# Will this change to a Trainium2 kernel pass its check?

The kernel runs 4 model parts in a row (moonenc, mixerb, ret350, qwenmoe) on the 8 cores of one Trainium2 chip. It is written with Tile and Bass and kept as a source tree under src/, which a build step joins into one file. The check builds it, runs it in the instruction-level simulator with the race detector on, and compares the outputs with a reference. The source before the change passes.

## The change

~~~diff
--- a/src/qwenmoe/norm.py
+++ b/src/qwenmoe/norm.py
@@ -3,14 +3,16 @@
 from src.common.tokens import BLOCK
 from src.qwenmoe.config import EPS, KC, ROWS, WIDTH, Y
 def emit(k):
-    nc, sq, r, mine = k.nc, k.buf("qw.sq"), k.buf("qw.r"), k.buf("qw.hTm")
+    nc, sq, r, n = k.nc, k.buf("qw.sq"), k.buf("qw.r"), KC // 2
     x = k.buf("y2T")[:, :, 0:ROWS]
     nc.vector.tensor_tensor(sq[:], x, x, op=ALU.mult)
     rms_columns(k, r[:], sq[:], 0, 6, EPS)
     pairs = lambda v: v.rearrange("p c (h a) -> p c h a", h=2)
-    spread = r[:].rearrange("p (h a) -> p h a", h=2).unsqueeze(1).to_broadcast([128, KC, 2, 16])
-    nc.vector.tensor_tensor(mine[:].rearrange("p c (a h) -> p c h a", h=2), pairs(x), spread, op=ALU.mult)
-    k.exchange.gather(k.buf("qw.hT")[:].rearrange("p r c t -> p r (c t)"), mine[:].rearrange("p c t -> p (c t)"), "R p f -> S p R f")
+    spread = r[:].rearrange("p (h a) -> p h a", h=2).unsqueeze(1).to_broadcast([128, n, 2, 16])
+    for i in range(2):
+        mine = k.buf(f"qw.hTm{i}")
+        nc.vector.tensor_tensor(mine[:].rearrange("p c (a h) -> p c h a", h=2), pairs(x[:, n * i : n * (i + 1), :]), spread, op=ALU.mult)
+        k.exchange.gather(k.buf(f"qw.hT{i}")[:].rearrange("p r c t -> p r (c t)"), mine[:].rearrange("p c t -> p (c t)"), "R p f -> S p R f")
     k.warm(18, 7)
 def residual(k):
     nc, x2 = k.nc, k.buf("qw.x2")
--- a/src/qwenmoe/plan.py
+++ b/src/qwenmoe/plan.py
@@ -17,8 +17,8 @@
         Buf("qw.mask", (128, 128), BF16, "rt.mlp", "qw.attn"),
         Buf("qw.sq", (128, KC, ROWS), BF16, "qw.norm", "qw.norm"),
         Buf("qw.r", (128, ROWS), F32, "qw.norm", "qw.norm"),
-        Buf("qw.hTm", (128, KC, ROWS), BF16, "qw.norm", "qw.qkv"),
-        Buf("qw.hT", (128, CORES, KC, ROWS), BF16, "rt.core", "qw.qkv"),
+        *(Buf(f"qw.hTm{i}", (128, KC // 2, ROWS), BF16, "qw.norm", "qw.qkv") for i in range(2)),
+        *(Buf(f"qw.hT{i}", (128, CORES, KC // 2, ROWS), BF16, "rt.core", "qw.qkv") for i in range(2)),
         Buf("qw.hV", (128, KC, TOKENS), BF16, "qw.qkv", "qw.qkv"),
         Buf("qw.x2", (ROWS, WIDTH), BF16, "qw.qkv", "qw.attn"),
         Buf("qw.xcols", (128, BLOCKS, COLS), BF16, "rt.core", "qw.out"),
--- a/src/qwenmoe/qkv.py
+++ b/src/qwenmoe/qkv.py
@@ -4,21 +4,24 @@
 from src.common.rope import turn
 from src.qwenmoe.config import COLS, HEAD, HEADS, KC, TOKENS
 def emit(k):
-    nc, hT, w = k.nc, k.buf("qw.hT"), k.buf("qw.w")
-    for j, n in ((1, "k"), (0, "q")):
-        ps = k.bank(j, (128, 2, TOKENS), F32)
-        for s in range(2):
-            for c in range(KC):
-                for h in range(HEADS):
-                    at = COLS * j + HEAD * h + 64 * s
-                    done = nc.tensor.matmul(ps[64 * h : 64 * (h + 1), s, :], lhsT=w[:, c, at : at + 64], rhs=hT[:, :, c, :], start=c == 0, stop=c == KC - 1, skip_group_check=True)
-        if j == 1:
-            k.stream.gate(done)
-        tables, bias = k.buf("qw.turns")[:, 1 - j], vectors.columns(k, "qwenmoe_b_" + n)
-        out, work = k.buf(f"qw.{n}T"), k.buf("qw.work")
-        turn(nc, (out[:, 0], out[:, 1]), (ps[:, 0], ps[:, 1]), tables[:, 0], tables[:, 1], [work[:, i] for i in range(4)], [bias[:, i : i + 1] for i in range(2)])
+    nc, w, n = k.nc, k.buf("qw.w"), KC // 2
+    hT = [k.buf(f"qw.hT{i}") for i in range(2)]
+    banks = {j: [k.bank(b + s, (128, TOKENS), F32) for s in range(2)] for j, b in ((1, 0), (0, 4))}
+    for part in range(2):
+        for j, ps in banks.items():
+            for s in range(2):
+                for c in range(n * part, n * (part + 1)):
+                    for h in range(HEADS):
+                        at = COLS * j + HEAD * h + 64 * s
+                        done = nc.tensor.matmul(ps[s][64 * h : 64 * (h + 1)], lhsT=w[:, c, at : at + 64], rhs=hT[part][:, :, c % n, :], start=c == 0, stop=c == KC - 1, skip_group_check=True)
+    k.stream.gate(done)
+    for j, name in ((1, "k"), (0, "q")):
+        tables, bias, ps = k.buf("qw.turns")[:, 1 - j], vectors.columns(k, "qwenmoe_b_" + name), banks[j]
+        out, work = k.buf(f"qw.{name}T"), k.buf("qw.work")
+        turn(nc, (out[:, 0], out[:, 1]), (ps[0][:], ps[1][:]), tables[:, 0], tables[:, 1], [work[:, i] for i in range(4)], [bias[:, i : i + 1] for i in range(2)])
     hV = k.buf("qw.hV")
-    nc.scalar.copy(hV[:].rearrange("p c (r t) -> p r c t", r=CORES), hT[:])
+    for part in range(2):
+        nc.scalar.copy(hV[:, n * part : n * (part + 1)].rearrange("p c (r t) -> p r c t", r=CORES), hT[part][:])
     ps, cols = k.bank(2, (128, 2, COLS), F32), slice(2 * COLS, 3 * COLS)
     for i in range(2):
         accumulate(nc, ps[:, i, :], [(hV[:, c, 128 * i : 128 * (i + 1)], w[:, c, cols]) for c in range(KC)])
--- a/src/schedule.py
+++ b/src/schedule.py
@@ -62,7 +62,7 @@
     out["mx.chan"] = [lambda: channel_mlp.emit(k)]
     out["rt.norm"] = [lambda: ret_norm.emit(k), ret_fold]
     out["rt.qkvg"] = [lambda: qkvg.emit(k), lambda: tokens_first(k, k.buf("y1")[:], k.buf("y1T")[:], 6, nc.scalar.copy)]
-    out["rt.core"] = [lambda: retention.emit(k), lambda: send(1), lambda: meet("qw.hT", "qw.xcols", "qw.mixall0", "qw.mixall1", "qw.yall", also=[every[2]], more=1)]
+    out["rt.core"] = [lambda: retention.emit(k), lambda: send(1), lambda: meet("qw.hT0", "qw.hT1", "qw.xcols", "qw.mixall0", "qw.mixall1", "qw.yall", also=[every[2]], more=1)]
     out["rt.out"] = [lambda: gate.emit(k), lambda: ret_out.emit(k)]
     out["rt.mlp"] = [ret_mlp_and_fold]
     out["qw.norm"] = [lambda: store(0, 0, 5), lambda: store(1, 0, 5), lambda: qwen_norm.emit(k)]
~~~

## Review

The diff splits qw.hT into qw.hT0 and qw.hT1 and uses k.bank with numbers 0, 1, 4 and 5, k.exchange.gather twice and meet with one more name. Where are bank, gather, meet and the stream gate defined in src/, and who else calls bank?

~~~text
$ grep -rnE 'def bank|def gather|def meet|def gate|\.bank\(|hT|def buf|class Buf' src
src/qwenmoe/norm.py:6:    nc, sq, r, mine = k.nc, k.buf("qw.sq"), k.buf("qw.r"), k.buf("qw.hTm")
src/qwenmoe/norm.py:13:    k.exchange.gather(k.buf("qw.hT")[:].rearrange("p r c t -> p r (c t)"), mine[:].rearrange("p c t -> p (c t)"), "R p f -> S p R f")
src/qwenmoe/start.py:6:        ps = k.bank(7, (128, 2, 128), BF16)
src/qwenmoe/plan.py:9:def bufs():
src/qwenmoe/plan.py:20:        Buf("qw.hTm", (128, KC, ROWS), BF16, "qw.norm", "qw.qkv"),
src/qwenmoe/plan.py:21:        Buf("qw.hT", (128, CORES, KC, ROWS), BF16, "rt.core", "qw.qkv"),
src/qwenmoe/attention.py:13:        self.scores = [k.bank(b, (128, TOKENS), F32) for b in (2, 3, 4, 7)]
src/qwenmoe/attention.py:14:        self.flat, self.out = ([k.bank(b + h, s, d) for h in range(HEADS)] for b, s, d in ((5, (128, 3, 128), BF16), (0, (128, TOKENS), F32)))
src/qwenmoe/out_proj.py:9:    ps = [k.bank(2 + u, (128, COLS), F32) for u in range(BLOCKS)]
src/qwenmoe/qkv.py:7:    nc, hT, w = k.nc, k.buf("qw.hT"), k.buf("qw.w")
src/qwenmoe/qkv.py:9:        ps = k.bank(j, (128, 2, TOKENS), F32)
src/qwenmoe/qkv.py:14:                    done = nc.tensor.matmul(ps[64 * h : 64 * (h + 1), s, :], lhsT=w[:, c, at : at + 64], rhs=hT[:, :, c, :], start=c == 0, stop=c == KC - 1, skip_group_check=True)
src/qwenmoe/qkv.py:21:    nc.scalar.copy(hV[:].rearrange("p c (r t) -> p r c t", r=CORES), hT[:])
src/qwenmoe/qkv.py:22:    ps, cols = k.bank(2, (128, 2, COLS), F32), slice(2 * COLS, 3 * COLS)
src/mixerb/channel_mlp.py:8:    hT, up, down, hidT = k.buf("mx.hT"), k.buf("mx.wup"), k.buf("mx.wdown"), k.buf("mx.hidT")
src/mixerb/channel_mlp.py:9:    pairs = lambda m: [(up[:, c, 128 * m : 128 * (m + 1)], hT[:, c, :]) for c in range(KC)]
src/mixerb/channel_mlp.py:10:    ps = k.bank(4, (128, CC, ROWS), F32)
src/mixerb/channel_mlp.py:11:    mlp.emit(k, mlp.Mlp(hT, up, pairs, hidT, down, ps, mlp.transposed(down, hidT, ps), vectors.columns(k, "mixerb_b_c0up"), k.buf("mx.wide")))
src/mixerb/plan.py:11:def bufs():
src/mixerb/plan.py:31:        Buf("mx.hT", (128, KC, ROWS), BF16, "mx.cnorm", "mx.chan"),
src/mixerb/channel_norm.py:10:    x, hn, hT, xT = k.buf("mx.x"), k.buf("mx.hn"), k.buf("mx.hT"), k.buf("mx.xT")
src/mixerb/channel_norm.py:15:    px = k.bank(6, (128, CC, ROWS), F32)
src/mixerb/channel_norm.py:18:    ps = k.bank(7, (128, KC, ROWS), BF16)
src/mixerb/channel_norm.py:20:    gained(nc, hT[:], ps[:], k.buf("mx.gc")[:], k.buf("mx.bc")[:])
src/mixerb/token_mix.py:11:    ps = k.bank(0, (128, TC, PER_CORE), F32)
src/mixerb/token_mix.py:21:        ps = k.bank(1 + g, (ROWS, 4, PER_CORE), F32)
src/schedule.py:60:    out["mx.tok"] = [lambda: token_mix.emit(k), lambda: send(0), lambda: meet("rt.hT0", "rt.hT1", "rt.sgall", "rt.statsall", "rt.mixall", also=[every[1]])]
src/schedule.py:65:    out["rt.core"] = [lambda: retention.emit(k), lambda: send(1), lambda: meet("qw.hT", "qw.xcols", "qw.mixall0", "qw.mixall1", "qw.yall", also=[every[2]], more=1)]
src/ret350/norm.py:14:        mine = k.buf(f"rt.hTm{i}")
src/ret350/norm.py:17:        k.exchange.gather(k.buf(f"rt.hT{i}")[:].rearrange(flat, a=16), mine[:].rearrange("p a c u -> p (a c u)"), "R p f -> S p R f")
src/ret350/start.py:6:        ps = k.bank(7 - i, (128, 4, 128), BF16)
src/ret350/mlp.py:8:    xT, sq, xg, r, hT, hidT, w = (k.buf("rt." + n) for n in ("xT", "sq2", "xg", "r", "hT2", "hidT", "wup"))
src/ret350/mlp.py:16:    nc.vector.tensor_tensor(hT[:], xg[:], r[:].unsqueeze(1).to_broadcast(shape), op=ALU.mult)
src/ret350/mlp.py:17:    ps = k.bank(4, shape, F32)
src/ret350/mlp.py:18:    pairs = lambda m: [(w[:, c, 128 * m : 128 * (m + 1)], hT[:, c, :]) for c in range(KC)]
src/ret350/mlp.py:20:    mlp.emit(k, mlp.Mlp(hT, w, pairs, hidT, down, ps, mlp.transposed(down, hidT, ps)))
src/ret350/gate.py:16:        ps = k.bank(4 + h, (128, 4, ROWS), F32)
src/ret350/plan.py:16:def bufs():
src/ret350/plan.py:29:        *(Buf(f"rt.hTm{i}", (128, 16, YC // 2, BLOCKS), BF16, "rt.norm", "rt.qkvg") for i in range(2)),
src/ret350/plan.py:30:        *(Buf(f"rt.hT{i}", (128, CORES * 16, YC // 2, BLOCKS), BF16, "mx.tok", "rt.qkvg") for i in range(2)),
(83 lines in all)
~~~

The definitions did not show within the 40 printed lines, but src/schedule.py:65 calls meet in phase rt.core and attention.py:13-14 takes banks 2, 3, 4 and 7 and, one per head, banks from 5 and from 0 on. How does src/schedule.py build meet and the phases around the changed call?

~~~text
$ cat -n src/schedule.py | sed -n '1,80p'
1	from src.common import consts, rank0, vectors
2	from src.common.arena import Arena, Buf
3	from src.common.base import BF16, CORES, ENGINE
4	from src.common.fold import fold
5	from src.common.kernel import LOG_EXP, Kernel
6	from src.common.stream import Group, Stream
7	from src.common.transposes import tokens_first
8	from src.mixerb import channel_mlp, channel_norm, norm, plan as mixer_plan, start as mixer_start, token_mix
9	from src.moonenc import attention, mlp, out_proj, plan as moon_plan, qkv, start as moon_start
10	from src.qwenmoe import attention as qwen_attention, norm as qwen_norm, out_proj as qwen_out, plan as qwen_plan, qkv as qwen_qkv, start as qwen_start
11	from src.ret350 import gate, mlp as ret_mlp, norm as ret_norm, out_proj as ret_out, plan as ret_plan, qkvg, retention, start as ret_start
12	STAGES = ["setup", *moon_plan.STAGES, *mixer_plan.STAGES, *ret_plan.STAGES, *qwen_plan.STAGES, "end"]
13	SHARDS = ret_plan.SHARDS | qwen_plan.SHARDS
14	ORDERED = {ENGINE.PE, ENGINE.Activation, ENGINE.DVE, ENGINE.Pool, ENGINE.SP}
15	def all_bufs():
16	    hand = [
17	        Buf("y0", (80, 416), BF16, "mx.norm", "mx.tok"),
18	        Buf("y1T", (128, 6, 80), BF16, "mx.chan", "rt.out"),
19	        Buf("y1", (80, 768), BF16, "rt.qkvg", "rt.core"),
20	        Buf("y2T", (128, 8, 64), BF16, "rt.mlp", "qw.qkv"),
21	        Buf("y2", (64, 1024), BF16, "qw.qkv", "qw.qkv"),
22	    ]
23	    shared = consts.bufs("setup", "end") + vectors.bufs("m0.attn", "qw.attn") + hand
24	    return shared + moon_plan.bufs() + mixer_plan.bufs() + ret_plan.bufs() + qwen_plan.bufs()
25	def steps(k, ins, outs):
26	    nc = k.nc
27	    every = [nc.dram_tensor(f"y{i}all", [CORES, rows, n], BF16)[:, :, :] for i, (rows, n) in enumerate(((80, 416), (80, 768), (64, 1024)))]
28	    meet = lambda *names, also=(), more=0: k.exchange.meet([*(k.buf(n)[:] for n in names), *also], len(names) + len(also) + more)
29	    send = lambda i: rank0.send(k, every[i], k.buf(f"y{i}")[:], every[i])
30	    store = lambda i, first, blocks: rank0.store_rows(k, outs[i], every[i], first, blocks)
31	    def setup():
32	        k.table(LOG_EXP)
33	        moon_start.load_rows(k)
34	        consts.make(k)
35	        meet("m0.all", "m0.mix")
36	        moon_start.pads(k)
37	    def late_setup():
38	        vectors.make(k, 5)
39	        ret_start.tables(k)
40	        k.warm(18, 5)
41	    def ret_fold():
42	        fold(k, k.buf("rt.w"), k.buf("rt.raw"), vectors.columns(k, "ret350_g_a"), 6, 2, [k.buf("rt.fold")[:]])
43	    def ret_mlp_and_fold():
44	        ps = ret_mlp.emit(k)
45	        qwen_start.mask(k)
46	        work = [k.buf("qw.fold")[:, i] for i in range(2)]
47	        fold(k, k.buf("qw.w"), k.buf("qw.raw"), vectors.columns(k, "qwenmoe_g_a"), 8, 8, work, alone=4)
48	        ret_mlp.finish(k, ps)
49	        qwen_start.tables(k)
50	    out = {"setup": [setup]}
51	    for i in range(2):
52	        for s, f in (("qkv", qkv.emit), ("attn", attention.emit), ("out", out_proj.emit), ("mlp", mlp.emit)):
53	            out[f"m{i}.{s}"] = [lambda f=f, i=i: f(k, i)]
54	    out["m0.qkv"] += [lambda: k.warm(16, 5), lambda: moon_start.tables(k), lambda: ret_start.gaps(k), lambda: consts.make_late(k)]
55	    out["m0.attn"] += [lambda: meet("m1.all", "m1.mix")]
56	    out["m1.qkv"] += [lambda: mixer_start.load_rows(k), lambda: k.warm(16, 5)]
57	    out["m1.attn"] += [lambda: ret_start.fade(k), lambda: meet("mx.hch", "mx.tmall", also=[every[0]])]
58	    out["m1.out"] += [lambda: mixer_start.reorder(k)]
59	    out["mx.norm"] = [lambda: norm.emit(k), late_setup]
60	    out["mx.tok"] = [lambda: token_mix.emit(k), lambda: send(0), lambda: meet("rt.hT0", "rt.hT1", "rt.sgall", "rt.statsall", "rt.mixall", also=[every[1]])]
61	    out["mx.cnorm"] = [lambda: channel_norm.emit(k)]
62	    out["mx.chan"] = [lambda: channel_mlp.emit(k)]
63	    out["rt.norm"] = [lambda: ret_norm.emit(k), ret_fold]
64	    out["rt.qkvg"] = [lambda: qkvg.emit(k), lambda: tokens_first(k, k.buf("y1")[:], k.buf("y1T")[:], 6, nc.scalar.copy)]
65	    out["rt.core"] = [lambda: retention.emit(k), lambda: send(1), lambda: meet("qw.hT", "qw.xcols", "qw.mixall0", "qw.mixall1", "qw.yall", also=[every[2]], more=1)]
66	    out["rt.out"] = [lambda: gate.emit(k), lambda: ret_out.emit(k)]
67	    out["rt.mlp"] = [ret_mlp_and_fold]
68	    out["qw.norm"] = [lambda: store(0, 0, 5), lambda: store(1, 0, 5), lambda: qwen_norm.emit(k)]
69	    out["qw.qkv"] = [lambda: tokens_first(k, k.buf("y2")[:], k.buf("y2T")[:], 3, nc.scalar.copy), lambda: send(2), lambda: qwen_qkv.emit(k), lambda: qwen_norm.residual(k)]
70	    out["qw.attn"] = [lambda: store(2, 128, 4), lambda: qwen_attention.emit(k)]
71	    out["qw.out"] = [lambda: qwen_out.emit(k), lambda: qwen_out.store(k)]
72	    return out
73	def run(tc, stack, ins, outs):
74	    arena = Arena(tc, stack, all_bufs(), STAGES)
75	    groups = moon_plan.groups(ins) + [Group("m0.attn", vectors.loads(ins))] + mixer_plan.groups(ins) + ret_plan.groups(ins, qwen_plan.groups(ins))
76	    k = Kernel(tc, ins, outs, arena, Stream(tc, arena, groups))
77	    todo = steps(k, ins, outs)
78	    stack.enter_context(tc.manual_schedule(engines=ORDERED))
79	    for stage in STAGES:
80	        arena.enter(stage)
~~~

Schedule lines 27-30 and 65 show that meet takes a count from its names, and 69 puts tokens_first with argument 3 and send(2) ahead of the q and k products. Which src/common files define the exchange, bank, gate and warm that these lines call?

~~~text
$ grep -rnE '^ *(def|class) ' src/common
src/common/tokens.py:6:def block_rows(m):
src/common/tokens.py:8:def own_rows(src, pid, first_token=0, blocks=BLOCKS):
src/common/tokens.py:11:def every_row(src, m, first_token=0):
src/common/rank0.py:7:def route(arm):
src/common/rank0.py:11:def send(k, slots, mine, every, own=True):
src/common/rank0.py:23:def on_rank0(k, engines, emit):
src/common/rank0.py:27:def store_rows(k, out, every, first_token, blocks):
src/common/rank0.py:28:    def emit():
src/common/base.py:9:def nbytes(dtype) -> int:
src/common/arena.py:8:class Buf:
src/common/arena.py:15:    def size(self):
src/common/arena.py:20:def solve(bufs, stages):
src/common/arena.py:34:class Arena:
src/common/arena.py:35:    def __init__(self, tc, stack, bufs, stages):
src/common/arena.py:44:    def enter(self, stage):
src/common/arena.py:46:    def get(self, name):
src/common/arena.py:53:    def bank(self, first, shape, dtype):
src/common/stream.py:9:class Load:
src/common/stream.py:14:def pieces(dst, src, size):
src/common/stream.py:26:def chunks(buf, src, part=slice(None), piece=PIECE):
src/common/stream.py:29:class Group:
src/common/stream.py:32:class Stream:
src/common/stream.py:33:    def __init__(self, tc, arena, groups):
src/common/stream.py:38:    def gate(self, ins):
src/common/stream.py:40:    def pump(self, stage):
src/common/stream.py:44:    def start(self, loads):
src/common/mlp.py:5:class Mlp:
src/common/mlp.py:15:def emit(k, m):
src/common/mlp.py:41:def _group(nc, out, pairs):
src/common/mlp.py:45:def _light(nc, m, g, part, ps, fed, summed, lit):
src/common/mlp.py:57:def transposed(w, hidT, out):
src/common/mlp.py:58:    def group(c):
src/common/mlp.py:62:def down(k, ps, hidT, w):
src/common/signals.py:1:class Signals:
src/common/signals.py:2:    def __init__(self, tc):
src/common/signals.py:4:    def __call__(self, names):
src/common/consts.py:4:def bufs(first, last):
src/common/consts.py:13:def identity(nc, out):
src/common/consts.py:16:def make(k):
src/common/consts.py:22:def make_late(k):
(71 lines in all)
~~~

Schedule line 74 hands all tiles and stages to Arena from src/common/arena.py, imported at line 2. How does Arena place tiles such as qw.hT?

~~~text
$ cat -n src/common/arena.py | sed -n '1,80p'
1	from dataclasses import dataclass
2	from src.common.base import PSUM, nbytes
3	SBUF_BYTES = 205 * 1024
4	BANK_BYTES = 2048
5	BANKS = 8
6	ALIGN = 64
7	@dataclass(frozen=True)
8	class Buf:
9	    name: str
10	    shape: tuple
11	    dtype: object
12	    first: str
13	    last: str
14	    @property
15	    def size(self):
16	        n = nbytes(self.dtype)
17	        for d in self.shape[1:]:
18	            n *= d
19	        return -(-n // ALIGN) * ALIGN
20	def solve(bufs, stages):
21	    at = {s: i for i, s in enumerate(stages)}
22	    placed, offsets = [], {}
23	    for b in sorted(bufs, key=lambda b: (-b.size, at[b.first])):
24	        assert b.name not in offsets and at[b.first] <= at[b.last], b
25	        taken = sorted((o, o + p.size) for o, p in placed if at[p.first] <= at[b.last] and at[b.first] <= at[p.last])
26	        offset = 0
27	        for low, high in taken:
28	            if offset + b.size <= low:
29	                break
30	            offset = max(offset, high)
31	        placed.append((offset, b))
32	        offsets[b.name] = offset
33	    return offsets, max(o + p.size for o, p in placed)
34	class Arena:
35	    def __init__(self, tc, stack, bufs, stages):
36	        self.bufs = {b.name: b for b in bufs}
37	        self.stages = stages
38	        self.offsets, self.used = solve(bufs, stages)
39	        assert self.used <= SBUF_BYTES, f"the plan needs {self.used} of {SBUF_BYTES} bytes"
40	        self.sbuf = stack.enter_context(tc.tile_pool(name="arena", bufs=1))
41	        self.psum = stack.enter_context(tc.tile_pool(name="banks", bufs=1, space=PSUM))
42	        self.stage = stages[0]
43	        self.live, self.count = {}, 0
44	    def enter(self, stage):
45	        self.stage = stage
46	    def get(self, name):
47	        b, at = self.bufs[name], self.stages.index
48	        assert at(b.first) <= at(self.stage) <= at(b.last), f"{name} used in {self.stage}, planned {b.first}..{b.last}"
49	        if name not in self.live:
50	            tag = name.replace(".", "_")
51	            self.live[name] = self.sbuf.tile(list(b.shape), b.dtype, name=tag, tag=tag, offset=self.offsets[name])
52	        return self.live[name]
53	    def bank(self, first, shape, dtype):
54	        self.count += 1
55	        tag = f"bank{first}_{self.count}"
56	        return self.psum.tile(list(shape), dtype, name=tag, tag=tag, offset=first * BANK_BYTES)
~~~

Arena lines 20-33 place tiles first-fit by descending size over stage ranges, and 53-56 place a bank at 2048 bytes times its number in a new tile. Neither the helpers of the exchange nor all of k have shown. In which src lines do exchange, Signals, gather, meet, and warm appear?

~~~text
$ grep -rnE 'exchange|Exchange|Signals|signals|gather|def warm|def tokens_first|def rms_columns|def columns|def turn|def accumulate|psum|class Kernel' src
src/qwenmoe/norm.py:13:    k.exchange.gather(k.buf("qw.hT")[:].rearrange("p r c t -> p r (c t)"), mine[:].rearrange("p c t -> p (c t)"), "R p f -> S p R f")
src/qwenmoe/norm.py:19:    k.exchange.scatter(k.buf("qw.xcols")[:], x2[:], "R (u a) (S c) -> S (R a) u c", a=BLOCK)
src/qwenmoe/attention.py:49:    def turn(self, h):
src/qwenmoe/attention.py:75:        k.exchange.gather(k.buf(f"qw.mixall{h}")[:], a.mixT[h][:], "R p t -> S p R t")
src/mixerb/norm.py:19:    k.exchange.scatter(k.buf("mx.hch")[:], h16[:], "R (m a) (S c) -> S (R a) m c", a=BLOCK)
src/mixerb/token_mix.py:25:    k.exchange.scatter(k.buf("mx.tmall")[:], tm[:], "R p S c -> S p R c")
src/schedule.py:28:    meet = lambda *names, also=(), more=0: k.exchange.meet([*(k.buf(n)[:] for n in names), *also], len(names) + len(also) + more)
src/schedule.py:85:    k.exchange.leave()
src/ret350/norm.py:17:        k.exchange.gather(k.buf(f"rt.hT{i}")[:].rearrange(flat, a=16), mine[:].rearrange("p a c u -> p (a c u)"), "R p f -> S p R f")
src/ret350/retention.py:37:    k.exchange.scatter(k.buf("rt.statsall")[:], stats[:], "R (S a) u c -> S (u a) R c")
src/ret350/retention.py:38:    k.exchange.scatter(k.buf("rt.mixall")[:], mix[:], "R (S a) u c -> S (u a) R c")
src/ret350/qkvg.py:25:    k.exchange.scatter(k.buf("rt.sgall")[:], sg[:], "R (S a) u c -> S (u a) R c")
src/common/rank0.py:12:    cc, arrived = k.exchange.cc, k.exchange.free.pop(0)
src/common/arena.py:41:        self.psum = stack.enter_context(tc.tile_pool(name="banks", bufs=1, space=PSUM))
src/common/arena.py:56:        return self.psum.tile(list(shape), dtype, name=tag, tag=tag, offset=first * BANK_BYTES)
src/common/stream.py:54:            self.tc.add_manual_dep(section, self.held_by.ins.name, info, reason="weights wait for the exchange")
src/common/signals.py:1:class Signals:
src/common/rope.py:7:def turn_pairs(nc, out, x, cos2, sin2, work):
src/common/rope.py:13:def turn(nc, out, x, cos, sin, work, bias=None):
src/common/transposes.py:10:def tokens_first(k, out, yT, bank, copy):
src/common/vectors.py:30:def columns(k, name):
src/common/matmul.py:1:def accumulate(nc, out, pairs, first=True, last=True):
src/common/exchange.py:2:class Exchange:
src/common/exchange.py:18:    def gather(self, out, src, pattern, **sizes):
src/common/norms.py:20:def rms_columns(k, r, squares, twice, bank, eps):
src/common/kernel.py:2:from src.common.exchange import Exchange
src/common/kernel.py:3:from src.common.signals import Signals
src/common/kernel.py:5:class Kernel:
src/common/kernel.py:10:        self.exchange, self.signal = Exchange(tc), Signals(tc)
src/common/kernel.py:17:    def warm(self, n, bank):
src/moonenc/attention.py:33:    def turn(self, j):
src/moonenc/attention.py:76:    k.exchange.scatter(k.buf(p + "mix")[:], mine[:], "R (S a) m e -> S (m a) R e", a=BLOCK)
src/moonenc/qkv.py:14:    k.exchange.scatter(k.buf(p + "all")[:].rearrange("p m j e -> p m (j e)"), qkv[:].rearrange("t h j e -> t (h j e)"), "R (m a) (S f) -> S (R a) m f", a=BLOCK)
~~~

Plan lines 17-24 in the diff declare the tiles that now split, and Arena line 25 decides their neighbours by stage. Which shapes, stages, shards and groups does src/qwenmoe/plan.py give, and what runs through qw.norm and qw.qkv?

~~~text
$ cat -n src/qwenmoe/plan.py | sed -n '1,60p'
1	from src.common.arena import Buf
2	from src.common.base import BF16, CORES, F32
3	from src.common.stream import Group, Load
4	from src.qwenmoe.config import BLOCKS, COLS, HEADS, KC, OC, ROWS, TOKENS, WIDTH, Y
5	STAGES = ["qw.norm", "qw.qkv", "qw.attn", "qw.out"]
6	SHARD = ("core_a", "core_b", "hbm")
7	SHARDS = {f"qwenmoe_w_{n}": (None, SHARD) for n in "qkvo"} | {f"qwenmoe_b_{n}": (SHARD,) for n in "qkv"}
8	LOAD, FOLD, OUT = "rt.norm", "rt.mlp", "qw.qkv"
9	def bufs():
10	    return [
11	        Buf("qw.raw", (128, 2 * KC, 3 * COLS), BF16, LOAD, FOLD),
12	        Buf("qw.fold", (128, 2, 3 * COLS), F32, FOLD, FOLD),
13	        Buf("qw.w", (128, KC, 3 * COLS), BF16, FOLD, "qw.qkv"),
14	        Buf("qw.wo", (128, OC, COLS), BF16, OUT, "qw.out"),
15	        Buf("qw.tables", (128, 2, 2, 64), BF16, LOAD, "rt.mlp"),
16	        Buf("qw.turns", (128, 2, 2, TOKENS), F32, "rt.mlp", "qw.qkv"),
17	        Buf("qw.mask", (128, 128), BF16, "rt.mlp", "qw.attn"),
18	        Buf("qw.sq", (128, KC, ROWS), BF16, "qw.norm", "qw.norm"),
19	        Buf("qw.r", (128, ROWS), F32, "qw.norm", "qw.norm"),
20	        Buf("qw.hTm", (128, KC, ROWS), BF16, "qw.norm", "qw.qkv"),
21	        Buf("qw.hT", (128, CORES, KC, ROWS), BF16, "rt.core", "qw.qkv"),
22	        Buf("qw.hV", (128, KC, TOKENS), BF16, "qw.qkv", "qw.qkv"),
23	        Buf("qw.x2", (ROWS, WIDTH), BF16, "qw.qkv", "qw.attn"),
24	        Buf("qw.xcols", (128, BLOCKS, COLS), BF16, "rt.core", "qw.out"),
25	        Buf("qw.work", (128, 4, TOKENS), F32, "qw.qkv", "qw.qkv"),
26	        Buf("qw.qT", (128, 2, TOKENS), BF16, "qw.qkv", "qw.attn"),
27	        Buf("qw.kT", (128, 2, TOKENS), BF16, "qw.qkv", "qw.attn"),
28	        Buf("qw.v", (128, 2, COLS), BF16, "qw.qkv", "qw.attn"),
29	        Buf("qw.max", (128, HEADS, 2), F32, "qw.attn", "qw.attn"),
30	        Buf("qw.sum", (128, HEADS, 2), F32, "qw.attn", "qw.attn"),
31	        Buf("qw.p", (128, HEADS, 2, TOKENS), BF16, "qw.attn", "qw.attn"),
32	        Buf("qw.pT", (128, HEADS, 3, 128), BF16, "qw.attn", "qw.attn"),
33	        *(Buf(f"qw.mixT{h}", (128, TOKENS), BF16, "qw.attn", "qw.out") for h in range(HEADS)),
34	        *(Buf(f"qw.mixall{h}", (128, CORES, TOKENS), BF16, "rt.core", "qw.out") for h in range(HEADS)),
35	        Buf("qw.y", (128, BLOCKS, COLS), BF16, "qw.out", "qw.out"),
36	        Buf("qw.yall", (128, BLOCKS, CORES * COLS), BF16, "rt.core", "end"),
37	    ]
38	def groups(ins):
39	    g = lambda name: ins["qwenmoe_" + name]
40	    whole = (slice(None),)
41	    rows = lambda w: w.rearrange("(c p) n -> p c n", p=128)
42	    cols = lambda j: (slice(None), slice(None), slice(COLS * j, COLS * (j + 1)))
43	    small = [Load("qw.tables", (slice(None), i), rows(g(n))) for i, n in enumerate(("cos", "sin"))]
44	    return [
45	        Group(LOAD, small),
46	        Group(LOAD, [Load("qw.raw", cols(j), rows(g("w_" + n))) for j, n in enumerate("qkv")]),
47	        Group(OUT, [Load("qw.wo", whole, rows(g("w_o")))]),
48	    ]
~~~

The plan gives qw.hT as 128 x CORES x KC x ROWS in BF16 from rt.core to qw.qkv, and the grep put the class Exchange at src/common/exchange.py:2 with gather at 18. How many semaphores and counts does it assign per call and per meeting, and who waits on arrivals?

~~~text
$ cat -n src/common/exchange.py | sed -n '1,80p'
1	from src.common.base import ALL_CORES
2	class Exchange:
3	    def __init__(self, tc):
4	        self.tc, self.block = tc, None
5	    def meet(self, outs, sems):
6	        self.leave()
7	        self.block = self.tc.collective(replica_groups=ALL_CORES, shared_outs=list(outs), sems=sems)
8	        self.cc = self.block.__enter__()
9	        self.free = list(self.cc.sems)
10	    def leave(self):
11	        if self.block is not None:
12	            self.block.__exit__(None, None, None)
13	            self.block = None
14	    def _send(self, out, src, sizes, **pattern):
15	        arrived = self.free.pop(0)
16	        inc = self.cc.remote_dma_broadcast_einops(out, src, remote_sem=arrived, sizes=sizes, **pattern)
17	        self.cc.wait_inc(arrived, inc, acquire=[out])
18	    def gather(self, out, src, pattern, **sizes):
19	        self._send(out, src, sizes, repeat=pattern)
20	    def scatter(self, out, src, pattern, **sizes):
21	        self._send(out, src, sizes, rearrange=pattern)
~~~

The grep put Kernel at src/common/kernel.py:5 with warm at line 17, and the changed norm still calls warm(18, 7) before the products. What do warm, bank and buf do, and can warm collide with banks 0, 1, 4 or 5?

~~~text
$ cat -n src/common/kernel.py | sed -n '1,60p'
1	from src.common.base import BF16, F32
2	from src.common.exchange import Exchange
3	from src.common.signals import Signals
4	LOG_EXP, GELU = "natural_log_exp_and_others", "gelu_apprx_tanh_and_others"
5	class Kernel:
6	    def __init__(self, tc, ins, outs, arena, stream):
7	        self.tc, self.nc = tc, tc.nc
8	        self.ins, self.outs = ins, outs
9	        self.arena, self.stream = arena, stream
10	        self.exchange, self.signal = Exchange(tc), Signals(tc)
11	    def buf(self, name):
12	        return self.arena.get(name)
13	    def bank(self, first, shape, dtype):
14	        return self.arena.bank(first, shape, dtype)
15	    def table(self, name):
16	        self.nc.scalar.preload_act_table_set(name)
17	    def warm(self, n, bank):
18	        zeros, ps = self.buf("zeros"), self.bank(bank, (128, 512), F32)
19	        for _ in range(n):
20	            self.nc.tensor.matmul(ps[:], lhsT=zeros[:, 0:128], rhs=zeros[:], start=True, stop=True)
~~~

Arena line 56 makes the byte range of a bank depend on its shape, and the plan shapes other than CORES come from src/qwenmoe/config.py, which the diff imports. What values do the names TOKENS, KC, ROWS, HEAD, COLS and HEADS have?

~~~text
$ grep -rnE '^(KC|TOKENS|ROWS|COLS|HEAD|HEADS|CORES|BLOCK|BLOCKS|Y|YC|WIDTH)\b.*=|^[A-Z, ]+ = ' src
src/qwenmoe/config.py:1:TOKENS, ROWS, BLOCKS = 256, 32, 2
src/qwenmoe/config.py:2:WIDTH, Y = 2048, 1024
src/qwenmoe/config.py:3:HEADS, HEAD = 2, 128
src/qwenmoe/config.py:4:COLS = HEADS * HEAD
src/qwenmoe/config.py:5:KC = 8
src/qwenmoe/config.py:6:OC = 16
src/qwenmoe/config.py:7:EPS, SCALE = 1e-6, 0.088388348
src/qwenmoe/config.py:8:MASK = -(2.0**100)
src/qwenmoe/plan.py:5:STAGES = ["qw.norm", "qw.qkv", "qw.attn", "qw.out"]
src/qwenmoe/plan.py:6:SHARD = ("core_a", "core_b", "hbm")
src/qwenmoe/plan.py:7:SHARDS = {f"qwenmoe_w_{n}": (None, SHARD) for n in "qkvo"} | {f"qwenmoe_b_{n}": (SHARD,) for n in "qkv"}
src/qwenmoe/plan.py:8:LOAD, FOLD, OUT = "rt.norm", "rt.mlp", "qw.qkv"
src/qwenmoe/attention.py:4:TURNS = ((0, 0), (1, 0), (1, 1))
src/qwenmoe/attention.py:5:TILES = [(h, j) for h in range(HEADS) for j in range(2)]
src/qwenmoe/attention.py:6:NAMES = ("scored", "topped", "lit", "inverted", "scaled", "turned", "copied0", "copied1", "mixed", "out0", "out1")
src/mixerb/norm.py:6:PARTS = (slice(0, Y), slice(0, WIDTH - Y))
src/mixerb/config.py:1:TOKENS, WIDTH, Y = 640, 768, 416
src/mixerb/config.py:5:KC = 6
src/mixerb/config.py:6:CC = 6
src/mixerb/config.py:7:EPS = 1e-6
src/mixerb/plan.py:7:STAGES = ["mx.norm", "mx.tok", "mx.cnorm", "mx.chan"]
src/mixerb/plan.py:8:TOKEN, SMALL = "m1.attn", "m1.attn"
src/mixerb/plan.py:9:UP = (("m0.attn", 0, 1, SLOW), ("m0.out", 1, 3, SLOW), ("m1.attn", 3, 4, PIECE), ("m1.attn", 4, 5, SLOW), ("m1.out", 5, 6, PIECE))
src/mixerb/plan.py:10:DOWN = (("m1.out", 0, 14, PIECE), ("m1.out", 14, 24, SLOW))
src/schedule.py:12:STAGES = ["setup", *moon_plan.STAGES, *mixer_plan.STAGES, *ret_plan.STAGES, *qwen_plan.STAGES, "end"]
src/schedule.py:13:SHARDS = ret_plan.SHARDS | qwen_plan.SHARDS
src/schedule.py:14:ORDERED = {ENGINE.PE, ENGINE.Activation, ENGINE.DVE, ENGINE.Pool, ENGINE.SP}
src/ret350/config.py:1:TOKENS, FIRST, ROWS, BLOCKS = 512, 128, 64, 4
src/ret350/config.py:2:WIDTH, Y, DUP = 1024, 768, 256
src/ret350/config.py:3:KC, YC, DC = 8, 6, 2
src/ret350/config.py:4:HEADS, DK, DV, HALF = 4, 256, 512, 256
src/ret350/config.py:6:QKVG = 2 * DK + 2 * HALF
src/ret350/config.py:7:OC = 16
src/ret350/config.py:8:HIDDEN, HC = 2048, 16
src/ret350/config.py:10:KSCALE = 0.0625
src/ret350/plan.py:6:STAGES = ["rt.norm", "rt.qkvg", "rt.core", "rt.out", "rt.mlp"]
src/ret350/plan.py:8:SHARDS = {
src/ret350/plan.py:15:SMALL, QKV, OUT, UP, DOWN = "m0.out", "mx.cnorm", "mx.cnorm", "mx.chan", "rt.norm"
src/ret350/retention.py:4:ORDER = (2, 3, 0, 1)
src/ret350/retention.py:5:OUT = ((2, ORDER[:2]), (3, ORDER[:2]), (0, ORDER), (1, ORDER))
(82 lines in all)
~~~

With TOKENS 256, an old pair took 2 x 256 x 4 = 2048 bytes, one bank; each new half takes 1024 bytes in its own bank, and warm names bank 7. Exchange line 15 takes one semaphore per send. The gate is now set after the q products too: what does src/common/stream.py hold back until then?

~~~text
$ cat -n src/common/stream.py | sed -n '26,75p'
26	def chunks(buf, src, part=slice(None), piece=PIECE):
27	    return [Load(buf, (slice(None), part), src[:, part], piece)]
28	@dataclass(frozen=True)
29	class Group:
30	    stage: str
31	    loads: list
32	class Stream:
33	    def __init__(self, tc, arena, groups):
34	        self.tc, self.nc, self.arena = tc, tc.nc, arena
35	        self.groups = list(groups)
36	        self.ring = [tc.alloc_semaphore(f"stream{i}") for i in range(RING)]
37	        self.turn, self.held_by = 0, None
38	    def gate(self, ins):
39	        self.held_by = ins
40	    def pump(self, stage):
41	        for g in self.groups:
42	            if g.stage == stage:
43	                self.start(g.loads)
44	    def start(self, loads):
45	        sem = self.ring[self.turn % RING]
46	        self.turn += 1
47	        names = list(dict.fromkeys(x.buf for x in loads))
48	        todo = [piece for x in loads for piece in pieces(self.arena.get(x.buf)[x.index], x.src, x.piece)]
49	        with self.tc.tile_critical(name="load_" + names[0].replace(".", "_"), done={(sem, DMA_INC * len(todo)): [self.arena.get(n)[:] for n in names]}) as section:
50	            for dst, src in todo:
51	                self.nc.sync.dma_start(out=dst, in_=src).then_inc(sem, DMA_INC)
52	        if self.held_by is not None:
53	            info = mybir.DependencyInfo(mybir.DependencyClass.Sync, mybir.DependencyReason.DATA)
54	            self.tc.add_manual_dep(section, self.held_by.ins.name, info, reason="weights wait for the exchange")
55	            self.held_by = None
~~~

Stream lines 52-55 hang a load that follows the gate on that matmul, so a later gate only delays it, provided the load is emitted after it; those lines do not show where pump runs. The meeting of schedule line 65 now asks 7 + 1 = 8 semaphores. Do lib collectives limit sems?

~~~text
$ grep -rnE 'def collective\b|def wait_inc|def remote_dma_broadcast|len\(.*sems|sems *(<|>|<=|>=|:)|num_sems|MAX_.*SEM|shared_outs' lib/concourse
(library or docs, not printed)
~~~

The lib grep pointed to kernels/custom_comms/integration.py:3153 and 3235, which compare the semaphores that two RDH AllReduce kernels need with the free ones; neither is the meeting of this kernel, and how many are free was not shown. Line 56 of the arena and the stream's pump decide the banks and the gate: which other code opens banks with interleaved sums, and where does pump run?

~~~text
$ grep -rnE '\.bank\(|pump\(|rms_columns\(|skip_group_check' src
src/qwenmoe/norm.py:9:    rms_columns(k, r[:], sq[:], 0, 6, EPS)
src/qwenmoe/start.py:6:        ps = k.bank(7, (128, 2, 128), BF16)
src/qwenmoe/attention.py:13:        self.scores = [k.bank(b, (128, TOKENS), F32) for b in (2, 3, 4, 7)]
src/qwenmoe/attention.py:14:        self.flat, self.out = ([k.bank(b + h, s, d) for h in range(HEADS)] for b, s, d in ((5, (128, 3, 128), BF16), (0, (128, TOKENS), F32)))
src/qwenmoe/attention.py:35:            nc.tensor.matmul(ps[:, 0:n], lhsT=self.qT[rows, s, own], rhs=self.kT[rows, s, 0:n], start=s == 0, stop=False, skip_group_check=True)
src/qwenmoe/attention.py:36:        nc.tensor.matmul(ps[:, own], lhsT=self.ident[:], rhs=self.mask[:], start=False, stop=True, skip_group_check=True).then_inc(self.sem["scored"], 1)
src/qwenmoe/attention.py:61:        nc.tensor.matmul(out[:], lhsT=self.v[:, 0, cols], rhs=self.pT[:, h, 0:2].rearrange("p b t -> p (b t)"), start=True, stop=False, skip_group_check=True)
src/qwenmoe/attention.py:62:        nc.tensor.matmul(out[:, 128:], lhsT=self.v[:, 1, cols], rhs=self.pT[:, h, 2], start=False, stop=True, skip_group_check=True).then_inc(self.sem["mixed"], 1)
src/qwenmoe/out_proj.py:9:    ps = [k.bank(2 + u, (128, COLS), F32) for u in range(BLOCKS)]
src/qwenmoe/qkv.py:9:        ps = k.bank(j, (128, 2, TOKENS), F32)
src/qwenmoe/qkv.py:14:                    done = nc.tensor.matmul(ps[64 * h : 64 * (h + 1), s, :], lhsT=w[:, c, at : at + 64], rhs=hT[:, :, c, :], start=c == 0, stop=c == KC - 1, skip_group_check=True)
src/qwenmoe/qkv.py:22:    ps, cols = k.bank(2, (128, 2, COLS), F32), slice(2 * COLS, 3 * COLS)
src/mixerb/channel_mlp.py:10:    ps = k.bank(4, (128, CC, ROWS), F32)
src/mixerb/channel_norm.py:15:    px = k.bank(6, (128, CC, ROWS), F32)
src/mixerb/channel_norm.py:18:    ps = k.bank(7, (128, KC, ROWS), BF16)
src/mixerb/token_mix.py:11:    ps = k.bank(0, (128, TC, PER_CORE), F32)
src/mixerb/token_mix.py:21:        ps = k.bank(1 + g, (ROWS, 4, PER_CORE), F32)
src/schedule.py:84:            k.stream.pump(stage)
src/ret350/norm.py:9:    rms_columns(k, r[:], sq[:], DC, 6, EPS)
src/ret350/start.py:6:        ps = k.bank(7 - i, (128, 4, 128), BF16)
src/ret350/mlp.py:13:    rms_columns(k, r[:], sq[:], 0, 6, EPS)
src/ret350/mlp.py:17:    ps = k.bank(4, shape, F32)
src/ret350/gate.py:16:        ps = k.bank(4 + h, (128, 4, ROWS), F32)
src/ret350/out_proj.py:6:    ps = k.bank(0, (128, KC, ROWS), F32)
src/ret350/retention.py:12:    scores = {u: k.bank(u, (128, TOKENS), F32) for u in ORDER}
src/ret350/retention.py:13:    out = [k.bank(4 + u, (128, HALF), F32) for u in range(BLOCKS)]
src/ret350/qkvg.py:9:    banks = {(name, s): k.bank(2 * j + s, (128, TOKENS), F32) for j, name in enumerate("kq") for s in range(2)}
src/ret350/qkvg.py:19:        ps = k.bank(4 + u, (128, 2 * HALF), F32)
src/common/stream.py:40:    def pump(self, stage):
src/common/mlp.py:19:    banks = [k.bank(BANKS[g], (128, part.stop - part.start, rows), F32) for g, part in enumerate(parts)]
src/common/mlp.py:39:                last = nc.tensor.matmul(out, lhsT=lhsT, rhs=rhs, start=c == 0, stop=c == chunks - 1, skip_group_check=True)
src/common/transposes.py:12:    ps = k.bank(bank, (rows, chunks, 128), BF16)
src/common/vectors.py:27:    ps = k.bank(bank, (128, COUNT), BF16)
src/common/norms.py:20:def rms_columns(k, r, squares, twice, bank, eps):
src/common/norms.py:22:    ps = k.bank(bank, (128, n), F32)
src/common/kernel.py:14:        return self.arena.bank(first, shape, dtype)
src/common/kernel.py:18:        zeros, ps = self.buf("zeros"), self.bank(bank, (128, 512), F32)
src/moonenc/norm.py:9:    ps = k.bank(7, (KP, KC, ROWS), BF16)
src/moonenc/mlp.py:13:    y = k.bank(5, (ROWS, WIDTH), F32)
src/moonenc/attention.py:12:        self.sets = [k.bank(2 * i, (128, 2, 512), F32) for i in range(3)]
(45 lines in all)
~~~

The last grep showed rms_columns on bank 6, no qwenmoe bank that spans two, a ret350 split over four banks at qkvg.py:9, and pump at schedule.py:84, but not whether pump follows the steps. Still open: the total of the arena, the supply of semaphores, and pump's place. Does the changed kernel pass the check?

## Verdict

1. The change halves qw.hT and qw.hTm, gathers twice, sums k in banks 0 and 1 and q in banks 4 and 5, and moves the gate after both.
2. Banks: arena.py:53-56 puts each tile at its number x 2048 bytes. A half has 256 x 4 = 1024 bytes. Before, the s loop closed one half of a bank before it started the next; now the halves interleave, but each in its own bank. Warm uses 7, v uses 2, tokens_first gets 3, rms_columns 6. No overlap with 0, 1, 4, 5. Start at c == 0 and stop at c == 7 span both parts.
3. Arrivals: exchange.py:15-17 pops a semaphore for each gather and acquires its own destination; no count is shared. schedule.py:28 counts names, so the meeting grows from 7 to 8. That the chip has 8 free is likely, but open.
4. Tiles: each half is its own Buf over the old stages, and arena.py:25 keeps overlapping stages apart. Half sizes are 8 x 4 x 32 x 2 = 2048 and 256 bytes, the same sum as before. The sort moves, so the total under line 39 is open, likely fine.
5. Gate: stream.py:52-55 delays the next load until a later matmul. A cycle is unlikely as long as pump (schedule.py:84) follows the steps; this was not read.
6. Indices: c % 4 in part c // 4 matches w[:, c] and both hV copies. The values should match.
The risk that weighs most is the interleaved sums in step 2, and separate banks close it.

Forecast: passes.

## The check

~~~text
tile_stack_moonenc_mixerb_ret350_qwenmoe.py: 50 modules, 1433 lines
Relative error of output 0 in the simulator: 4.237e-03
Relative error of output 1 in the simulator: 5.105e-03
Relative error of output 2 in the simulator: 7.610e-03
Relative error of output 3 in the simulator: 8.335e-03
1 passed
~~~

## What the pass rests on

The check passed, so the halved tiles and separate banks hold in the run. The separate bank for each half s is the choice with the most weight, since part 1 resumes s = 0 after s = 1 has started. What do the docs say that start does to the rest of a bank?

~~~text
$ grep -rnE 'zero region|zero_region|pending.zero|pending_zero|skip_group_check' docs
(library or docs, not printed)
~~~

Which lines of the library's bass.py describe how start=True marks the bytes of a bank, and what skip_group_check leaves out?

~~~text
$ grep -rnE 'zero region|zero_region|pending.zero|pending_zero|skip_group_check' lib/concourse/bass.py
(nothing)
~~~

The PSUM page (docs/trainium-docs/memories/02-psum.md, lines 111, 126, 127 and 156) answers that a matmul with start=True clears the written marks of the whole 2 KiB bank on the 32-partition quadrants it writes, so the next start=False matmul of a sum still open there overwrites its partial sum; line 226 says that under skip_group_check=True the group lint of the simulator no longer applies and a mistake of this kind appears as wrong numbers, except that adding onto data of another tensor still raises. The grep of bass.py printed nothing. Does putting both halves s back in one bank break the values?

The separate bank for each half s in src/qwenmoe/qkv.py keeps the start of s = 1 away from the open sum of s = 0. With both halves in one 2048-byte bank, s = 0 adds chunks 0 to 3, then the start of s = 1 clears the written marks of the bank, and chunk 4 of s = 0 overwrites that sum. Half 0 of k and of q keeps chunks 4 to 7 alone, so the attention scores should be wrong. No order is lost, and skip_group_check=True silences the group check.

~~~diff
--- a/src/qwenmoe/qkv.py
+++ b/src/qwenmoe/qkv.py
@@ -6,7 +6,8 @@
 def emit(k):
     nc, w, n = k.nc, k.buf("qw.w"), KC // 2
     hT = [k.buf(f"qw.hT{i}") for i in range(2)]
-    banks = {j: [k.bank(b + s, (128, TOKENS), F32) for s in range(2)] for j, b in ((1, 0), (0, 4))}
+    pairs = {j: k.bank(b, (128, 2, TOKENS), F32) for j, b in ((1, 0), (0, 4))}
+    banks = {j: [pairs[j][:, s] for s in range(2)] for j in pairs}
     for part in range(2):
         for j, ps in banks.items():
             for s in range(2):
~~~

Likely wrong values: the build and the race detector should stay silent, outputs 0 to 2 should keep their errors of 4.237e-03, 5.105e-03 and 7.610e-03, and output 3 should fail with an error far above 8.335e-03.

~~~text
tile_stack_moonenc_mixerb_ret350_qwenmoe.py: 50 modules, 1434 lines
Relative error of output 0 in the simulator: 4.237e-03
Relative error of output 1 in the simulator: 5.105e-03
Relative error of output 2 in the simulator: 7.610e-03
Relative error of output 3 in the simulator: 1.601e-01
E   AssertionError: relative error 1.601088e-01 > 2e-2 in output 3
E   assert 0.16010879298880162 < 0.02
1 failed
~~~

## Why

In src/qwenmoe/qkv.py the changed loop runs chunks 0 to 3 of half s = 0, then those of s = 1, and later returns to s = 0. Per docs/trainium-docs/memories/02-psum.md, on TRN2 a start=True matmul clears the written bits of its whole 2 KiB bank on the 32-partition quadrants it writes, and a start=False matmul overwrites where the bit is clear. Separate banks keep the start of s = 1 off the sum of s = 0. With both halves in one bank, output 3 failed at 1.601e-01 against 8.335e-03; outputs 0 to 2 kept their errors. The runs do not isolate the two gathers, the eighth semaphore, the placement or the gate. These sums held one after the other in a shared bank, or interleaved in separate banks; interleaved in one bank they gave wrong values.

Read before the verdict: src/schedule.py:1-80, src/common/arena.py:1-80, src/qwenmoe/plan.py:1-60, src/common/exchange.py:1-80, src/common/kernel.py:1-60, src/common/stream.py:26-75.
